# Will this change to a Trainium2 kernel pass its check?

The kernel runs 3 model parts in a row (switch, bloom560, glmedge) on the 8 cores of one Trainium2 chip. It is written with Tile and Bass and kept as a source tree under src/, which a build step joins into one file. The check builds it, runs it in the instruction-level simulator with the race detector on, and compares the outputs with a reference. The source before the change passes.

## The change

~~~diff
--- a/src/schedule.py
+++ b/src/schedule.py
@@ -70,10 +70,11 @@
     env.enter("sw.attn")
     t["v"] = env.sb("sw_v")
     v = sw_qkv.values(env, t)
-    sw_attend.attend(env, t, [lambda: (q(), v[0]()), lambda: (q_b(), v[1](), q_a()), v[2], busiest.by_core])
+    sw_attend.attend(env, t, [lambda: (q(), v[0]()), lambda: (q_b(), v[1]()), lambda: (q_a(), v[2]())])
     sw_attend.swap(env, t)
     env.enter("sw.proj")
     sw_inputs.share_b(env, t)
+    busiest.by_core()
     busiest.rounds()
     sw_project.add_own(env, t)
     keep_warm(env, 2, "low")
--- a/src/switch/plan.py
+++ b/src/switch/plan.py
@@ -9,7 +9,7 @@
     *(Slot(f"sw_ht{n}", (4, KD, 128), "sw.norm", "sw.attn") for n in range(2)),
     Slot("sw_raw_w", (KD, 192), "sw.norm", "sw.qkv", bufs=3),
     Slot("sw_ga", (KD,), "sw.norm", "sw.qkv"),
-    Slot("sw_wq", (KD, 128), "sw.norm", "sw.qkv"),
+    Slot("sw_wq", (KD, 128), "sw.norm", "sw.attn"),
     Slot("sw_wk", (KD, 128), "sw.norm", "sw.qkv"),
     Slot("sw_wv", (KD, 128), "sw.norm", "sw.attn"),
     Slot("sw_bias_a", (BIAS_A + 64,), "sw.norm", "sw.attn"),
--- a/src/switch/qkv.py
+++ b/src/switch/qkv.py
@@ -75,5 +75,5 @@
             accumulate(env, banks[j // 4][:, j % 4, :], ((t["ht"][j // 4][:, j % 4, k, :], t["wv"][:, k, :]) for k in range(KD)))
     def copy(n):
         evacuate(env, t["v"][:, 4 * n:4 * n + 4, :], banks[n][:], "act")
-    return [lambda: products(0, 1), lambda: (products(2, 3), copy(0), products(4)), lambda: (products(5, 6, 7), copy(1))]
+    return [lambda: products(0, 1), lambda: (products(2, 3), copy(0)), lambda: (products(4, 5, 6, 7), copy(1))]
 
~~~

## Review

The change moves busiest.by_core and the q_a closure in src/schedule.py, lengthens the slot sw_wq in src/switch/plan.py, and shifts value products in src/switch/qkv.py. What does the schedule around sw.attn look like, and which stages lie before and after it?

~~~text
$ cat -n src/schedule.py | sed -n '1,80p'
1	from src.bloom import attend as bl_attend
2	from src.bloom import inputs as bl_inputs
3	from src.bloom import mlp as bl_mlp
4	from src.bloom import norm as bl_norm
5	from src.bloom import output as bl_output
6	from src.bloom import project as bl_project
7	from src.bloom import qkv as bl_qkv
8	from src.bloom.plan import BL_SLOTS
9	from src.common.env import Env
10	from src.common.linear import keep_warm, spread
11	from src.common.plan import COMMON_SLOTS, attention_slots
12	from src.common.vectors import LATE
13	from src.glm import down as gl_down
14	from src.glm import hidden as gl_hidden
15	from src.glm import inputs as gl_inputs
16	from src.glm import output as gl_output
17	from src.glm import prep as gl_prep
18	from src.glm.plan import GL_SLOTS
19	from src.switch import attend as sw_attend
20	from src.switch import combine as sw_combine
21	from src.switch import inputs as sw_inputs
22	from src.switch import project as sw_project
23	from src.switch import qkv as sw_qkv
24	from src.switch import route as sw_route
25	from src.switch.config import BIAS_A, BIAS_B
26	from src.switch.plan import SW_SLOTS
27	ORDER = ["sw.norm", "sw.qkv", "sw.attn", "sw.proj", "sw.combine", "bl.norm", "bl.qkv", "bl.attn", "bl.proj", "bl.hot",
28	         "bl.cold", "gl.hidden", "gl.down", "bl.last", "gl.out"]
29	def run(tc, ins, outs):
30	    slots = COMMON_SLOTS + SW_SLOTS + BL_SLOTS + GL_SLOTS + attention_slots("sw") + attention_slots("bl")
31	    env = Env(tc, ins, outs, slots, ORDER, sw_inputs.SW_LOADS + bl_inputs.BL_LOADS + gl_inputs.GL_LOADS)
32	    with tc.manual_schedule():
33	        switch(env)
34	        bloom(env)
35	        glm(env)
36	    env.close()
37	def switch(env):
38	    t, b = env.t, env.b
39	    env.enter("sw.norm")
40	    env.find_core()
41	    sw_inputs.load_gain(env, t)
42	    sw_attend.open_swap(env, t)
43	    env.consts.first()
44	    sw_inputs.load_tokens(env, t)
45	    sw_inputs.load_weights(env, t, "qk")
46	    sw_inputs.load_gates(env, t)
47	    sent = sw_qkv.norm(env, t)
48	    sw_inputs.load_weights(env, t, "v", sent)
49	    sw_inputs.load_tables(env, t, sent)
50	    sw_qkv.gained_weights(env, t, "qk", env.nc.vector)
51	    busiest = sw_route.Busiest(env, t)
52	    busiest.masks()
53	    t["gm"] = env.sb("sw_gm")
54	    spread(env, t["gm"], t["gm_row"], ("act", "act"))
55	    sw_inputs.load_own(env, t, sw_qkv.first_half(env, t))
56	    late = env.vec.load(LATE, "v_late_rows")
57	    env.w.open("start")
58	    env.consts.rest()
59	    sw_attend.prepare(env, t)
60	    sw_qkv.gained_weights(env, t, "v", env.nc.gpsimd)
61	    sw_inputs.spread_table(env.nc.gpsimd, t["bias_b"], BIAS_B)
62	    bl_inputs.clear_folded(env, b)
63	    bl_inputs.load_norm(env, b)
64	    env.enter("sw.qkv")
65	    q, q_b, q_a = sw_qkv.second_half(env, t, lambda: sw_inputs.spread_table(env.nc.vector, t["bias_a"], BIAS_A))
66	    bl_inputs.load_slope(env, b)
67	    env.w.small_loads()
68	    env.consts.orders()
69	    sw_inputs.share_wo(env, t)
70	    env.enter("sw.attn")
71	    t["v"] = env.sb("sw_v")
72	    v = sw_qkv.values(env, t)
73	    sw_attend.attend(env, t, [lambda: (q(), v[0]()), lambda: (q_b(), v[1](), q_a()), v[2], busiest.by_core])
74	    sw_attend.swap(env, t)
75	    env.enter("sw.proj")
76	    sw_inputs.share_b(env, t)
77	    busiest.rounds()
78	    sw_project.add_own(env, t)
79	    keep_warm(env, 2, "low")
80	    sw_route.load_most(env, t)
~~~

The file shows three phase entries around the change: sw.qkv at line 64, sw.attn at line 70, sw.proj at line 75, with by_core moving past line 76. What do the closures q, q_b, q_a and the values list do in src/switch/qkv.py?

~~~text
$ cat -n src/switch/qkv.py | sed -n '1,80p'
1	import concourse.bass as bass
2	from src.common.kinds import ALU, F32, P, bcast
3	from src.common.linear import accumulate, evacuate, keep_warm
4	from src.common.norms import inverse_root, sum_squares
5	from src.common.transpose import transpose_blocks
6	from src.switch.config import D, EPS, KD
7	def norm(env, t):
8	    nc, scales, scaled, flipped = env.nc, {}, {}, {}
9	    def squares(g):
10	        ss = scales[g] = env.sb("sw_ss")
11	        for i in (0, 1):
12	            sum_squares(env, ss[:, i:i + 1], t["x"][2 * g + i][:], env.sb("sw_sq")[:], on="act" if i else "dve")
13	    def scale(i):
14	        xs = scaled[i] = env.sb("sw_xs")
15	        nc.vector.tensor_scalar(out=xs[:], in0=t["x"][i][:], scalar1=scales[i // 2][:, i % 2:i % 2 + 1], scalar2=None, op0=ALU.mult)
16	    def flip(i):
17	        flipped[i] = transpose_blocks(env, "low" if i % 2 else "mid", scaled.pop(i), KD, step=KD)
18	    def copy(i):
19	        tiles = t["ht"][i // 2][:].rearrange("p (a two) k t -> p a two (k t)", two=2)
20	        return nc.vector.tensor_copy(out=tiles[:, i % 2, bass.ds(env.half, 1), :], in_=flipped.pop(i)[:].rearrange("p k t -> p (k t)").unsqueeze(1))
21	    def tile(i):
22	        return lambda rank: t["ht"][i // 2][:, i % 2 * 2 + rank % 2, :, :].rearrange("p k t -> p (k t)")
23	    keep_warm(env, 12, "half")
24	    squares(0)
25	    inverse_root(env, scales[0][:], scales[0][:], 1.0 / D, EPS)
26	    squares(1)
27	    scale(0), scale(1)
28	    flip(0), flip(1)
29	    inverse_root(env, scales[1][:], scales[1][:], 1.0 / D, EPS)
30	    copy(0), scale(2), copy(1)
31	    keep_warm(env, 2, "half")
32	    scale(3)
33	    flip(2), flip(3)
34	    copy(2)
35	    last = copy(3)
36	    t["swap"].run(*(t["swap"].to_peer(tile(i), tile(i), t["ht"][i // 2][:, :, :, :]) for i in range(4)))
37	    keep_warm(env, 6, "half")
38	    return last
39	def gained_weights(env, t, names, on):
40	    ga = bcast(t["g_a"][:], 64)
41	    for name in names:
42	        raw = t["raw_" + name]
43	        w = t["w" + name] = env.sb("sw_w" + name)
44	        on.tensor_tensor(out=w[:, :, 0:64], in0=raw[:, :, bass.ds(env.half * 64, 64)], in1=ga, op=ALU.mult)
45	        on.tensor_tensor(out=w[:, :, 64:128], in0=raw[:, :, 128:192], in1=ga, op=ALU.mult)
46	def backwards(ap):
47	    return ap.rearrange("p (n t) -> p n t", t=P)[:, :, ::-1]
48	def product(env, t, name, n, bank):
49	    return accumulate(env, bank.rearrange("p (i t) -> p i t", i=4), (
50	        (t["w" + name][:, k, :], t["ht"][n][:, :, k, :]) for k in range(KD)))[0]
51	def first_half(env, t):
52	    t["q_ps"], t["k_ps"] = env.ps("lows", [P, 1024], F32), [env.ps("half", [P, 512], F32) for _ in range(2)]
53	    first = product(env, t, "q", 0, t["q_ps"][:, 0:512])
54	    product(env, t, "k", 0, t["k_ps"][0][:])
55	    return first
56	def second_half(env, t, beside):
57	    t["k"] = [env.sb(f"sw_k{n}") for n in range(2)]
58	    tiles = t["q_ps"][:].rearrange("p (n t) -> p n t", t=P)
59	    def copy_q(n, on):
60	        evacuate(env, backwards(t["q"][n][0:64, :]), tiles[0:64, n * 4:n * 4 + 4], on, scale=0.125)
61	    def copy_b():
62	        evacuate(env, backwards(t["qb"][64:128, :]), tiles[64:128, bass.ds(env.half * 4, 4), :], "dve", scale=0.125)
63	    copy_q(0, "dve")
64	    beside()
65	    evacuate(env, t["k"][0][:], t["k_ps"][0][:], "act")
66	    product(env, t, "k", 1, t["k_ps"][1][:])
67	    evacuate(env, t["k"][1][:], t["k_ps"][1][:], "act")
68	    return lambda: product(env, t, "q", 1, t["q_ps"][:, 512:1024]), copy_b, lambda: copy_q(1, "act")
69	def values(env, t):
70	    banks = {}
71	    def products(*tiles):
72	        for j in tiles:
73	            if j % 4 == 0:
74	                banks[j // 4] = env.ps("mid", [P, 4, P], F32)
75	            accumulate(env, banks[j // 4][:, j % 4, :], ((t["ht"][j // 4][:, j % 4, k, :], t["wv"][:, k, :]) for k in range(KD)))
76	    def copy(n):
77	        evacuate(env, t["v"][:, 4 * n:4 * n + 4, :], banks[n][:], "act")
78	    return [lambda: products(0, 1), lambda: (products(2, 3), copy(0), products(4)), lambda: (products(5, 6, 7), copy(1))]
~~~

Where are the slots sw_wq, sw_v and the other switch slots declared, and until which phases do they live?

~~~text
$ cat -n src/switch/plan.py | sed -n '1,80p'
1	from src.common.arena import Slot
2	from src.switch.config import BIAS_A, BIAS_B, D, EXPERTS, F, KD, KF, SLOTS, STACK
3	SLOT_COLS = EXPERTS * SLOTS
4	SW_SLOTS = [
5	    Slot("sw_x", (D,), "sw.norm", "sw.norm", bufs=4),
6	    Slot("sw_sq", (D,), "sw.norm", "sw.norm", bufs=2),
7	    Slot("sw_ss", (2,), "sw.norm", "sw.norm", "f32", bufs=2),
8	    Slot("sw_xs", (D,), "sw.norm", "sw.norm", bufs=4),
9	    *(Slot(f"sw_ht{n}", (4, KD, 128), "sw.norm", "sw.attn") for n in range(2)),
10	    Slot("sw_raw_w", (KD, 192), "sw.norm", "sw.qkv", bufs=3),
11	    Slot("sw_ga", (KD,), "sw.norm", "sw.qkv"),
12	    Slot("sw_wq", (KD, 128), "sw.norm", "sw.qkv"),
13	    Slot("sw_wk", (KD, 128), "sw.norm", "sw.qkv"),
14	    Slot("sw_wv", (KD, 128), "sw.norm", "sw.attn"),
15	    Slot("sw_bias_a", (BIAS_A + 64,), "sw.norm", "sw.attn"),
16	    Slot("sw_bias_b", (BIAS_B + 64,), "sw.norm", "sw.attn"),
17	    *(Slot(f"sw_q{n}", (512,), "sw.norm", "sw.attn") for n in range(2)),
18	    Slot("sw_qb", (512,), "sw.norm", "sw.attn"),
19	    *(Slot(f"sw_k{n}", (512,), "sw.qkv", "sw.attn") for n in range(2)),
20	    Slot("sw_v", (8, 128), "sw.attn", "sw.attn"),
21	    Slot("sw_mix_t", (8, 128), "sw.norm", "sw.proj"),
22	    Slot("sw_mix_in", (8, 128), "sw.norm", "sw.proj"),
23	    *(Slot(f"sw_wo{who}", (2, 2, D), "sw.norm", "sw.proj") for who in range(2)),
24	    Slot("sw_own", (D,), "sw.norm", "sw.proj"),
25	    Slot("sw_gm", (D,), "sw.norm", "sw.proj"),
26	    Slot("sw_gm_row", (D,), "sw.norm", "sw.proj", parts=1),
27	    Slot("sw_x2", (D,), "sw.proj", "sw.combine", "f32"),
28	    Slot("sw_sq2", (D // 2,), "sw.proj", "sw.proj", bufs=2),
29	    Slot("sw_sums", (2,), "sw.proj", "sw.proj", "f32"),
30	    Slot("sw_ss2", (1,), "sw.proj", "sw.combine", "f32"),
31	    Slot("sw_h2", (D,), "sw.proj", "sw.combine"),
32	    *(Slot(f"sw_x2_{n}", (D,), "sw.proj", "sw.combine") for n in ("high", "low")),
33	    Slot("sw_gates", (8, EXPERTS), "sw.norm", "sw.combine"),
34	    Slot("sw_gown", (EXPERTS,), "sw.norm", "sw.combine"),
35	    Slot("sw_each", (EXPERTS,), "sw.norm", "sw.combine"),
36	    Slot("sw_by_core", (16,), "sw.norm", "sw.combine"),
37	    Slot("sw_mask", (8, EXPERTS), "sw.norm", "sw.combine"),
38	    Slot("sw_mown", (EXPERTS,), "sw.norm", "sw.combine"),
39	    Slot("sw_most", (2,), "sw.norm", "sw.combine", "f32"),
40	    Slot("sw_rounds", (1,), "sw.norm", "sw.combine", "i32"),
41	    Slot("sw_pos", (EXPERTS,), "sw.norm", "sw.combine", "f32"),
42	    Slot("sw_pick", (SLOT_COLS,), "sw.proj", "sw.combine"),
43	    Slot("sw_gpick", (STACK, 128), "sw.proj", "sw.combine"),
44	    Slot("sw_gpick_t", (STACK, 128), "sw.proj", "sw.combine"),
45	    Slot("sw_gpick_s", (STACK, 128), "sw.proj", "sw.combine"),
46	    Slot("sw_gpick_t_more", (STACK, 128), "sw.proj", "sw.proj"),
47	    Slot("sw_out", (8, KD * SLOTS), "sw.proj", "sw.combine"),
48	    Slot("sw_in", (8, KD * SLOTS), "sw.proj", "sw.combine"),
49	    Slot("sw_in_more", (8, KD * SLOTS), "sw.proj", "sw.proj"),
50	    Slot("sw_gate", (KD, F), "sw.norm", "sw.combine"),
51	    Slot("sw_up", (KD, F), "sw.norm", "sw.combine"),
52	    Slot("sw_down", (KF, D), "sw.norm", "sw.combine"),
53	    Slot("sw_hid", (KF, SLOT_COLS), "sw.proj", "sw.combine"),
54	    Slot("sw_act", (SLOT_COLS,), "sw.proj", "sw.combine", "f32", bufs=4),
55	    *(Slot(f"sw_back{j}", (D,), "sw.proj", "sw.combine") for j in range(STACK)),
56	    *(Slot(f"sw_home{j}", (D,), "sw.proj", "sw.combine") for j in range(STACK)),
57	    *(Slot(f"sw_home_more{j}", (D,), "sw.proj", "sw.proj") for j in range(STACK)),
58	    Slot("sw_y0", (D,), "sw.combine", "bl.proj"),
59	]
~~~

Closure q at src/switch/qkv.py line 68 reads wq after sw.attn is entered, although the old slot ended at sw.qkv, and copy_q(1) plus value product 4 move one entry later. Hazards named: placement of longer sw_wq, PSUM ring order of "mid" and "lows", late writes of q1 and v, and by_core moved behind the swap. The declarations are at lines 4 to 59 of src/switch/plan.py, and sw_v lies in sw.attn alone. How does src/common/arena.py place slots whose phase ranges overlap or not, and what does it refuse?

~~~text
$ cat -n src/common/arena.py | sed -n '1,80p'
1	from dataclasses import dataclass
2	from math import prod
3	from concourse import mybir
4	from src.common.kinds import BF16, F32, P
5	SBUF_BYTES = 212_863 // 32 * 32
6	SIZE = {"bf16": 2, "f32": 4, "i32": 4}
7	BANKS = {"wide": (0, 2, 2), "half": (2, 1, 2), "mid": (4, 1, 2), "low": (6, 1, 2), "lows": (6, 2, 1)}
8	BANK_BYTES = 2048
9	@dataclass
10	class Slot:
11	    name: str
12	    shape: tuple
13	    first: str
14	    last: str
15	    dtype: str = "bf16"
16	    bufs: int = 1
17	    parts: int = P
18	    @property
19	    def bytes(self):
20	        return -(-prod(self.shape) * SIZE[self.dtype] // 32) * 32
21	def place(slots, order):
22	    at = {stage: i for i, stage in enumerate(order)}
23	    spans = {s.name: (at[s.first], at[s.last]) for s in slots}
24	    assert len(spans) == len(slots), "two slots have one name"
25	    placed, offsets = [], {}
26	    for s in sorted(slots, key=lambda s: (spans[s.name][0] - spans[s.name][1], -s.bytes * s.bufs)):
27	        a, b = spans[s.name]
28	        taken = sorted((o, o + n) for o, n, c, d in placed if c <= b and a <= d)
29	        off = 0
30	        for lo, hi in taken:
31	            if off + s.bytes * s.bufs <= lo:
32	                break
33	            off = max(off, hi)
34	        assert off + s.bytes * s.bufs <= SBUF_BYTES, f"{s.name}: {off} + {s.bytes * s.bufs} bytes do not fit"
35	        placed.append((off, s.bytes * s.bufs, a, b))
36	        offsets[s.name] = off
37	    return offsets
38	class Arena:
39	    def __init__(self, env, slots, order):
40	        self.slots = {s.name: s for s in slots}
41	        self.offsets = place(slots, order)
42	        self.types = {"bf16": BF16, "f32": F32, "i32": mybir.dt.int32}
43	        self.pool = env.stack.enter_context(env.tc.tile_pool(name="arena", bufs=1))
44	        self.banks = env.stack.enter_context(env.tc.psum_pool(name="banks", bufs=1))
45	        self.order, self.now, self.count = list(order), 0, 0
46	    def enter(self, stage):
47	        self.now += 1
48	        assert self.order[self.now - 1] == stage, f"stage {stage} is out of order"
49	    def sbuf(self, name):
50	        s = self.slots[name]
51	        now = self.order[self.now - 1]
52	        live = self.order[self.order.index(s.first):self.order.index(s.last) + 1]
53	        assert now in live, f"{name} lives in {live}, not in {now}"
54	        self.count += 1
55	        return self.pool.tile(
56	            [s.parts, *s.shape], self.types[s.dtype], name=f"{name}_{self.count}", tag=name, bufs=s.bufs,
57	            offset=self.offsets[name])
58	    def psum(self, name, shape, dtype):
59	        first, banks, bufs = BANKS[name]
60	        self.count += 1
61	        assert prod(shape[1:]) * (4 if dtype == F32 else 2) <= banks * BANK_BYTES
62	        return self.banks.tile(
63	            shape, dtype, name=f"{name}_{self.count}", tag=name, bufs=bufs, offset=first * BANK_BYTES,
64	            padded_shape=[P, banks * BANK_BYTES // (4 if dtype == F32 else 2)] if len(shape) == 2 else None)
~~~

Where does attend in src/switch/attend.py pass the list entries that the change regroups, and which tiles are read by its units?

~~~text
$ cat -n src/switch/attend.py | sed -n '1,80p'
1	import concourse.bass as bass
2	from src.common.attention import Group, Pipeline, Step, Unit
3	from src.common.exchange import RING, Link
4	from src.common.kinds import P
5	from src.common.linear import evacuate
6	def open_swap(env, t):
7	    t["mix_in"], t["ht"], t["wo"] = env.sb("sw_mix_in"), *([env.sb(f"sw_{name}{n}") for n in range(2)] for name in ("ht", "wo"))
8	    t["swap"] = Link(env, [t["mix_in"][:], *(tile[:, :, :, :] for tile in (*t["ht"], t["wo"][1]))], RING)
9	def prepare(env, t):
10	    t["mix_t"] = env.sb("sw_mix_t")
11	    t["q"], t["qb"] = [env.sb(f"sw_q{n}") for n in range(2)], env.sb("sw_qb")
12	    for n in range(2):
13	        env.nc.gpsimd.memset(t["q"][n][64:128, :], 0.0)
14	    env.nc.gpsimd.memset(t["qb"][0:64, :], 0.0)
15	    env.nc.gpsimd.memset(t["mix_t"][64:128, :, :], 0.0)
16	ORDER = [(0, i) for i in range(3)] + [(1, i) for i in range(4)] + [(0, i) for i in range(3, 8)]
17	def attend(env, t, extra):
18	    nc = env.nc
19	    mix_t = t["mix_t"]
20	    def flip(head, i):
21	        part, at = slice(head * 64, head * 64 + 64), 0 if i == 7 else i % 4
22	        def end(bank, mix, first, last):
23	            nc.tensor.matmul(bank[part, at, :], lhsT=mix[:, 0:64], rhs=env.consts.mirror[:], start=first, stop=last,
24	                             skip_group_check=True)
25	        return end
26	    def head_a(first, last, on):
27	        def end(bank):
28	            evacuate(env, mix_t[0:64, first:last + 1, :], bank[0:64, :, :], on)
29	        return end
30	    def head_b(bank):
31	        nc.vector.tensor_copy(out=mix_t[64:128, bass.ds(env.half * 4, 4), :], in_=bank[64:128, :, :])
32	        t["marks"] = [send(env, t, 1)]
33	    def unit(head, i):
34	        part, place = slice(head * 64, head * 64 + 64), slice(i % 4 * P, (i % 4 + 1) * P)
35	        q, bias, first = ((t["q"][i // 4], t["bias_a"], 896), (t["qb"], t["bias_b"], 384))[head]
36	        return Unit(q[:, place], lambda n, w: t["k"][n][:, 0:w], lambda j: t["v"][:, j, part],
37	                    bias[:, first - P * i:first - P * i + 1024], 1024, copy={6: "dve", 7: "apart"}.get(i, "turns"))
38	    groups = [Group({"A": (4, [head_a(0, 3, "act")]), "B": (4, [head_b])}), Group({"A": (3, [head_a(4, 6, "act")])}, "wide"),
39	              Group({"A": (1, [head_a(7, 7, "dve")])})]
40	    steps = [Step([unit(head, i)], flip(head, i), groups[(i >= 4) + (i == 7)], "AB"[head], "wide" if i == 7 else "low")
41	             for head, i in ORDER]
42	    Pipeline(env, "sw", steps).run(extra, 12, [
43	        ("values", 9), ("copy", 10, "dve"), ("invert", 10), ("scale", 9),
44	        ("flip", 11), ("copy", 11, "act"), ("finish", 7), ("invert", 11), ("copy", 11, "dve"), ("values", 10), ("scale", 10),
45	        ("end", 8), ("end", 9), ("values", 11), ("scale", 11), ("end", 10), ("finish", 10), ("end", 11), ("finish", 11)])
46	def send(env, t, head):
47	    part = slice(head * 64, head * 64 + 64)
48	    return t["swap"].broadcast(t["mix_in"][part, :, :], t["mix_t"][part, :, :], "rearrange", "R p S t -> S p R t")
49	def swap(env, t):
50	    for mark in (*t["marks"], send(env, t, 0)):
51	        mark()
52	    t["swap"].close()
~~~

Answer: src/switch/attend.py passes the list as extra to Pipeline.run with 12 steps (line 42); q[1] is read by units with i of 4 or more (line 35), and steps 3 to 6 read qb. What do scores and values of Pipeline do in src/common/attention.py?

~~~text
$ cat -n src/common/attention.py | sed -n '1,80p'
1	from dataclasses import dataclass
2	from typing import Any, Callable
3	from src.common.kinds import ACT, ALU, BF16, F32, P, bcast
4	HEAD = 64
5	@dataclass
6	class Unit:
7	    q: Any
8	    k: Callable
9	    v: Callable
10	    bias: Any
11	    width: int
12	    place: int = 0
13	    copy: str = "turns"
14	class Group:
15	    def __init__(self, parts: dict, bank="low"):
16	        self.parts, self.bank, self.ps, self.count = parts, bank, None, dict.fromkeys(parts, 0)
17	class Step:
18	    def __init__(self, units, flip: Callable, group: Group, part="", bank="low"):
19	        self.units, self.flip, self.group, self.part, self.bank = units, flip, group, part, bank
20	        self.out = self.total = self.inv = None
21	class Pipeline:
22	    def __init__(self, env, layer, steps):
23	        self.env, self.nc, self.layer, self.steps = env, env.nc, layer, steps
24	        self.units = [(step, unit) for step in steps for unit in step.units]
25	        self.s_ps, self.p, self.t_ps, self.pt = {}, {}, {}, {}
26	    def sb(self, name):
27	        return self.env.sb(f"{self.layer}_at_{name}")
28	    def scores(self, i):
29	        if i == len(self.units):
30	            return
31	        unit = self.units[i][1]
32	        ps = self.s_ps[i] = self.env.ps("wide", [P, 1024], F32)
33	        if unit.width < 640 and i > len(self.units) // 2:
34	            self.nc.tensor.matmul(ps[:, 0:256], lhsT=self.env.consts.ident[:], rhs=self.env.consts.warm[:, 0:256],
35	                                  start=True, stop=True)
36	        for n in range(0, unit.width, 512):
37	            w = min(512, unit.width - n)
38	            mm = self.nc.tensor.matmul(ps[:, n:n + w], lhsT=unit.q, rhs=unit.k(n // 512, w), start=True, stop=True)
39	            if i == n == 0:
40	                self.env.w.open(f"{self.layer}.attn", mm)
41	    def softmax(self, i):
42	        step, unit = self.units[i]
43	        w, s, top = unit.width, self.sb("s"), self.sb("top")
44	        self.nc.vector.tensor_tensor_reduce(out=s[:, :w], in0=self.s_ps.pop(i)[:, :w], in1=unit.bias, scale=-1.0,
45	                                            scalar=3.0e38, op0=ALU.add, op1=ALU.min, accum_out=top[:])
46	        if step.total is None:
47	            step.total = self.sb("sum")
48	        p = self.p[i] = self.sb("p")
49	        self.nc.scalar.activation(out=p[:, :w], in_=s[:, :w], func=ACT.Exp, bias=top[:], scale=-1.0,
50	                                  accum_out=step.total[:, unit.place:unit.place + 1])
51	    def tiles(self, i):
52	        unit = self.units[i][1]
53	        tiles = unit.width // P
54	        return tiles, tiles if tiles < 4 or unit.copy == "dve" else (tiles + 1) // 2
55	    def flip(self, i):
56	        p, apart, (tiles, cut) = self.p.pop(i), self.units[i][1].copy == "apart", self.tiles(i)
57	        for on in ("act", "dve"):
58	            if on == "act" or apart:
59	                ps = self.env.ps("mid", [P, 8, P], BF16)
60	            self.t_ps[i, on] = ps
61	        for j in (*range(cut, tiles), *range(cut)) if apart else range(tiles):
62	            self.nc.tensor.transpose(self.t_ps[i, "dve" if j < cut else "act"][:, j, :], p[:, j * P:(j + 1) * P],
63	                                     self.env.consts.ident[:])
64	    def copy(self, i, on):
65	        (tiles, cut), ps = self.tiles(i), self.t_ps[i, on]
66	        if on == "dve":
67	            pt = self.pt[i, on] = self.sb("ptd" if cut <= 4 else "pt")
68	            self.nc.vector.tensor_copy(out=pt[:, :cut, :], in_=ps[:, :cut, :])
69	        elif cut < tiles:
70	            pt = self.pt[i, on] = self.sb("pta")
71	            self.nc.scalar.copy(out=pt[:, :tiles - cut, :], in_=ps[:, cut:tiles, :])
72	    def values(self, i):
73	        step, unit = self.units[i]
74	        if step.out is None:
75	            step.out = self.env.ps(step.bank, [P, len(step.units), HEAD], F32)
76	        tiles, cut = self.tiles(i)
77	        for j in range(tiles):
78	            pt = self.pt[i, "dve"][:, j, :] if j < cut else self.pt[i, "act"][:, j - cut, :]
79	            self.nc.tensor.matmul(step.out[:, unit.place, :], lhsT=pt, rhs=unit.v(j), start=j == 0, stop=j == tiles - 1)
80	    def last_of_step(self, i):
~~~

What does the rest of src/common/attention.py do with the extras and the PSUM rings?

~~~text
$ cat -n src/common/attention.py | sed -n '81,160p'
81	        return 0 <= i < len(self.units) and self.units[i][0].units[-1] is self.units[i][1]
82	    def invert(self, i):
83	        if self.last_of_step(i):
84	            step, n = self.units[i][0], len(self.units[i][0].units)
85	            step.inv = self.sb("inv")
86	            self.nc.vector.reciprocal(out=step.inv[:, :n], in_=step.total[:, :n])
87	    def scale(self, i):
88	        if self.last_of_step(i):
89	            step, n = self.units[i][0], len(self.units[i][0].units)
90	            step.mix = self.sb("mix")
91	            self.nc.vector.tensor_tensor(out=step.mix[:, :n * HEAD].rearrange("p (n c) -> p n c", n=n), in0=step.out[:],
92	                                         in1=bcast(step.inv[:, :n], HEAD), op=ALU.mult)
93	    def end(self, i):
94	        if self.last_of_step(i):
95	            step, group, part = self.units[i][0], self.units[i][0].group, self.units[i][0].part
96	            if group.ps is None:
97	                group.ps = self.env.ps(group.bank, [P, max(n for n, _ in group.parts.values()), P], F32)
98	            group.count[part] += 1
99	            step.flip(group.ps, step.mix, group.count[part] == 1, group.count[part] == group.parts[part][0])
100	            return group.count[part] == group.parts[part][0]
101	    def finish(self, i):
102	        step = self.units[i][0]
103	        for copy in step.group.parts[step.part][1]:
104	            copy(step.group.ps)
105	    def run(self, extra, turns, tail):
106	        self.scores(0)
107	        for i in range(turns):
108	            self.scores(i + 1)
109	            self.softmax(i)
110	            self.invert(i - 2)
111	            if i >= 3:
112	                self.values(i - 3)
113	            if i >= 1:
114	                self.flip(i - 1)
115	            self.scale(i - 3)
116	            if i >= 1:
117	                self.copy(i - 1, "act")
118	            if i >= 2:
119	                self.copy(i - 2, "dve")
120	            if i < len(extra):
121	                extra[i]()
122	            if self.end(i - 4) and i + 1 < turns:
123	                self.finish(i - 4)
124	        for what, *args in tail:
125	            getattr(self, what)(*args)
~~~

What do by_core, masks, rounds and load_most in src/switch/route.py read, write and allocate?

~~~text
$ cat -n src/switch/route.py | sed -n '1,80p'
1	from src.common.kinds import ALU, AX, BF16, F32, P, bcast
2	from src.switch.config import EXPERTS, SLOTS, STACK
3	FAR = 4096.0
4	class Busiest:
5	    def __init__(self, env, t):
6	        self.env, self.nc, self.t = env, env.nc, t
7	        for n in ("mask", "each", "most", "by_core", "rounds", "mown", "pos"):
8	            t[n] = env.sb("sw_" + n)
9	    def masks(self):
10	        nc, t = self.nc, self.t
11	        nc.vector.tensor_scalar(out=t["mask"][:], in0=t["gates"][:], scalar1=0.0, scalar2=None, op0=ALU.not_equal)
12	        with nc.allow_low_precision("counts up to 8"):
13	            nc.vector.reduce_sum(out=t["each"][:], in_=t["mask"][:].rearrange("p n e -> p e n"), axis=AX.X)
14	        nc.vector.tensor_scalar(out=t["mown"][:], in0=t["gown"][:], scalar1=0.0, scalar2=None, op0=ALU.not_equal)
15	        nc.vector.tensor_scalar(out=t["pos"][:], in0=t["mown"][:], scalar1=-FAR, scalar2=FAR, op0=ALU.mult, op1=ALU.add)
16	    def by_core(self):
17	        nc, t, ps = self.nc, self.t, self.env.ps("mid", [P, 2, EXPERTS], F32)
18	        nc.tensor.matmul(ps[:, 0, :], lhsT=self.env.consts.block[:], rhs=t["each"][:], start=True, stop=True)
19	        nc.tensor.matmul(ps[:, 1, :], lhsT=self.env.consts.before[:], rhs=t["mown"][:], start=True, stop=True)
20	        nc.vector.reduce_max(out=t["most"][:, 0:1], in_=ps[:, 0, :], axis=AX.X)
21	        nc.vector.tensor_copy(out=t["by_core"][:, 0:1], in_=t["most"][:, 0:1])
22	        nc.vector.tensor_tensor(out=t["pos"][:], in0=t["pos"][:], in1=ps[:, 1, :], op=ALU.add)
23	    def rounds(self):
24	        nc, t, row = self.nc, self.t, self.env.ps("mid", [P, P], F32)
25	        nc.tensor.matmul(row[0:1, :], lhsT=t["by_core"][:, 0:1], rhs=self.env.consts.ident[:], start=True, stop=True)
26	        nc.vector.reduce_max(out=t["most"][0:1, 1:2], in_=row[0:1, :], axis=AX.X)
27	        nc.vector.tensor_copy(out=t["rounds"][0:1, :], in_=t["most"][0:1, 1:2])
28	def load_most(env, t):
29	    t["most_here"] = env.nc.values_load(t["rounds"][0:1, 0:1], min_val=0, max_val=P)
30	def pickers(env, t):
31	    nc = env.nc
32	    pick, gpick = t["pick"], t["gpick"]
33	    view = pick[:].rearrange("p (e s) -> p e s", e=EXPERTS)
34	    count = env.consts.count[:, 0:SLOTS].unsqueeze(1).broadcast_to([P, EXPERTS, SLOTS])
35	    nc.vector.tensor_tensor(out=view, in0=count, in1=bcast(t["pos"][:], SLOTS), op=ALU.is_equal)
36	    nc.vector.tensor_tensor(
37	        out=gpick[:].rearrange("p j (e c) -> p e j c", e=EXPERTS),
38	        in0=pick[:].rearrange("p (e j c) -> p e j c", e=EXPERTS, j=STACK),
39	        in1=t["gown"][:].unsqueeze(2).unsqueeze(3).broadcast_to([P, EXPERTS, STACK, SLOTS // STACK]), op=ALU.mult)
40	def turn_pickers(env, gpick, slot):
41	    turned = env.sb(slot)
42	    flipped = env.ps("low", [P, STACK, P], BF16)
43	    for j in range(STACK):
44	        env.nc.tensor.transpose(flipped[:, j, :], gpick[:, j, :], env.consts.ident[:])
45	    env.nc.vector.tensor_copy(out=turned[:], in_=flipped[:])
46	    return turned
47	def setup(env, t):
48	    for n in ("pick", "gpick"):
49	        t[n] = env.sb("sw_" + n)
50	    pickers(env, t)
51	def next_round(env, t):
52	    env.nc.vector.tensor_scalar(out=t["pos"][:], in0=t["pos"][:], scalar1=-float(SLOTS), scalar2=None, op0=ALU.add)
53	    pickers(env, t)
~~~

Answer: Pipeline.run (lines 107 to 123) calls extra[i] in turn i, so entries 0 to 2 stand before values(0) in turn 3; scores(8), the first reader of q[1], stands in turn 7. The diff keeps by_core before its reader rounds. Open: placement after sw_wq lengthens. What slots does src/common/plan.py declare?

~~~text
$ cat -n src/common/plan.py | sed -n '1,80p'
1	from src.common.arena import Slot
2	from src.common.vectors import LATE, count
3	COMMON_SLOTS = [
4	    Slot("c_ident", (128,), "sw.norm", "gl.out"),
5	    Slot("c_mirror", (128,), "sw.norm", "sw.attn"),
6	    Slot("c_natural", (128,), "sw.qkv", "bl.norm"),
7	    Slot("c_placed", (128,), "sw.qkv", "bl.attn"),
8	    Slot("c_ones", (128,), "sw.norm", "bl.proj"),
9	    Slot("c_note", (1,), "sw.norm", "gl.out", bufs=2),
10	    Slot("c_warm", (512,), "sw.norm", "gl.out"),
11	    Slot("c_before", (128,), "sw.norm", "sw.combine"),
12	    Slot("c_block", (128,), "sw.norm", "sw.combine"),
13	    Slot("c_raw", (128,), "sw.norm", "sw.attn", "i32"),
14	    Slot("c_count", (128,), "sw.norm", "sw.combine", "f32"),
15	    Slot("c_eps0", (1,), "sw.norm", "gl.hidden", "f32"),
16	    Slot("c_eps1", (1,), "sw.norm", "bl.proj", "f32"),
17	    Slot("v_late_rows", (128,), "sw.norm", "sw.combine"),
18	    Slot("v_late", (count(LATE),), "sw.combine", "bl.cold", "f32"),
19	]
20	def attention_slots(layer):
21	    stage = f"{layer}.attn"
22	    return [
23	        Slot(f"{layer}_at_s", (1024,), stage, stage, "f32", bufs=3),
24	        Slot(f"{layer}_at_p", (1024,), stage, stage, bufs=3),
25	        *(Slot(f"{layer}_at_pt{on}", (4, 128), stage, stage, bufs=3) for on in "ad"),
26	        Slot(f"{layer}_at_pt", (8, 128), stage, stage, bufs=2),
27	        Slot(f"{layer}_at_top", (1,), stage, stage, "f32", bufs=4),
28	        Slot(f"{layer}_at_sum", (2,), stage, stage, "f32", bufs=4),
29	        Slot(f"{layer}_at_inv", (2,), stage, stage, "f32", bufs=4),
30	        Slot(f"{layer}_at_mix", (128,), stage, stage, bufs=2),
31	    ]
~~~

What values do the config files give to D, KD, KF, F, EXPERTS, SLOTS, STACK, BIAS_A and BIAS_B?

~~~text
$ grep -rnE '^[A-Z][A-Z_0-9, ]* = ' src
src/main.py:3:ALL = ("core_a", "core_b", "hbm")
src/main.py:4:PAIR = ("core_a", "core_b")
src/bloom/config.py:1:TOKENS = 1024
src/bloom/config.py:2:D = 1024
src/bloom/config.py:3:KD = D // 128
src/bloom/config.py:4:NEW = 768
src/bloom/config.py:5:KQ = NEW // 128
src/bloom/config.py:6:TAIL = (D - NEW) // KQ
src/bloom/config.py:7:F = 4096
src/bloom/config.py:8:FH = F // 2
src/bloom/config.py:9:KF = FH // 128
src/bloom/config.py:10:EPS = 1e-5
src/bloom/config.py:11:SPAN = 1024
src/bloom/config.py:12:MASKED = -1.0e30
src/bloom/inputs.py:5:BL_LOADS = [
src/bloom/mlp.py:8:AHEAD = 7
src/bloom/mlp.py:9:HALF = P // 2
src/bloom/mlp.py:21:COLS = (slice(0, 512), slice(512, 1024))
src/bloom/mlp.py:22:ENDS = (slice(512, 768), slice(768, 1024))
src/bloom/project.py:12:PIECES = (slice(0, 512), slice(512, 768), slice(768, 1024))
src/bloom/plan.py:3:BL_SLOTS = [
src/bloom/attend.py:7:ORDER = (7, 6, 5, 4, 3, 2, 1, 0)
src/bloom/qkv.py:5:PARTS = ((0, 3), (3, 6))
src/switch/experts.py:6:COLS = EXPERTS * SLOTS
src/switch/experts.py:7:HALF = SLOTS // STACK
src/switch/experts.py:19:RING = ["mid", "low", "mid", "low"]
src/switch/config.py:1:TOKENS = 1024
src/switch/config.py:2:TILES = TOKENS // 128
src/switch/config.py:3:D = 768
src/switch/config.py:4:KD = D // 128
src/switch/config.py:5:HEADS = 12
src/switch/config.py:6:F = 1536
src/switch/config.py:7:KF = F // 128
src/switch/config.py:8:EXPERTS = 8
src/switch/config.py:9:EPS = 1e-6
src/switch/config.py:10:SLOTS = 32
src/switch/config.py:11:ROUNDS = 4
src/switch/config.py:12:STACK = 2
src/switch/config.py:13:BIAS_A = 1920
src/switch/config.py:14:BIAS_B = 1408
(91 lines in all)
~~~

src/common/plan.py gave the common and attention slots, src/switch/config.py gave D=768, KD=6 and the rest. Which mid and low banks do add_own and the projection take in src/switch/project.py?

~~~text
$ cat -n src/switch/project.py | sed -n '1,60p'
1	import concourse.bass as bass
2	from src.common.kinds import ALU, F32, P
3	from src.common.norms import sum_squares
4	from src.switch.config import D, EPS
5	HALF, THIRD = D // 2, D // 3
6	def add_own(env, t):
7	    t["proj_ps"] = [env.ps(bank, [P, THIRD], F32) for bank in ("mid", "low", "mid")]
8	    for n, ps in enumerate(t["proj_ps"]):
9	        env.nc.tensor.matmul(ps[:], lhsT=env.consts.ident[:], rhs=t["own"][:, n * THIRD:(n + 1) * THIRD], start=True, stop=False)
10	def project_out(env, t):
11	    t["x2"], t["h2"] = env.sb("sw_x2"), env.sb("sw_h2")
12	    for n, ps in enumerate(t["proj_ps"]):
13	        part = slice(n * THIRD, (n + 1) * THIRD)
14	        for who, wo in enumerate(t["wo"]):
15	            first = 4 - env.half * 4 if who else env.half * 4
16	            for h in range(2):
17	                for i in range(2):
18	                    mix = t["mix_in"][:, bass.ds(first + 2 * i + h, 1), :].rearrange("p c t -> p (c t)")
19	                    env.nc.tensor.matmul(ps[:], lhsT=mix, rhs=wo[:, h, i, part], start=False, stop=who == h == i == 1)
20	        env.nc.vector.tensor_tensor(out=t["h2"][:, part], in0=ps[:], in1=t["gm"][:, part], op=ALU.mult)
21	        env.nc.scalar.copy(out=t["x2"][:, part], in_=ps[:])
22	def scale(env, t):
23	    nc, sums = env.nc, env.sb("sw_sums")
24	    for n in range(2):
25	        sum_squares(env, sums[:, n:n + 1], t["x2"][:, n * HALF:(n + 1) * HALF], env.sb("sw_sq2")[:])
26	    s2 = t["s2"] = env.sb("sw_ss2")
27	    nc.vector.tensor_tensor(out=s2[:], in0=sums[:, 0:1], in1=sums[:, 1:2], op=ALU.add)
28	    nc.vector.tensor_scalar(out=s2[:], in0=s2[:], scalar1=1.0 / D, scalar2=EPS, op0=ALU.mult, op1=ALU.add)
29	    nc.vector.reciprocal(out=s2[:], in_=s2[:])
30	def split(env, t):
31	    nc = env.nc
32	    t["x2_parts"] = [env.sb(f"sw_x2_{n}") for n in ("high", "low")]
33	    nc.gpsimd.tensor_copy(out=t["x2_parts"][0][:], in_=t["x2"][:])
34	    nc.gpsimd.tensor_tensor(out=t["x2_parts"][1][:], in0=t["x2"][:], in1=t["x2_parts"][0][:], op=ALU.subtract)
~~~

project.py lines 7 to 9 take both mid slots after rounds. What follows load_most in the schedule?

~~~text
$ cat -n src/schedule.py | sed -n '76,125p'
76	    sw_inputs.share_b(env, t)
77	    busiest.rounds()
78	    sw_project.add_own(env, t)
79	    keep_warm(env, 2, "low")
80	    sw_route.load_most(env, t)
81	    env.w.open("sw.proj", env.note())
82	    sw_route.setup(env, t)
83	    keep_warm(env, 2, "half")
84	    sw_project.project_out(env, t)
85	    sw_combine.first_tokens(env, t)
86	    keep_warm(env, 16)
87	    sw_project.scale(env, t)
88	    sw_combine.scale_gates(env, t)
89	    bl_inputs.load_rows(env, b)
90	    sw_combine.more_rounds(env, t)
91	    env.w.open("experts", env.note())
92	    bl_inputs.load_folded(env, b)
93	    bl_inputs.load_wo(env, b)
94	    env.w.open("experts, late")
95	    sw_combine.first_round(env, t, lambda: (sw_project.split(env, t), bl_inputs.alibi(env, b)))
96	    env.enter("sw.combine")
97	    bl_qkv.open_share(env, b)
98	    env.w.open("gather", env.note())
99	    sw_combine.turn_gates(env, t)
100	    env.vec.turn(LATE, late, "v_late")
101	    row = b["first_stats"] = bl_norm.FirstStats(env)
102	    sw_combine.output(env, t, row)
103	def bloom(env):
104	    t, b = env.t, env.b
105	    row = b["first_stats"]
106	    env.enter("bl.norm")
107	    bl_norm.first_norm(env, t, b, row)
108	    bl_qkv.share(env, b)
109	    bl_inputs.fold_bias(env, b)
110	    bl_inputs.fold_weights(env, b)
111	    bl_inputs.spread_bias(env, b)
112	    bl_qkv.clear_queries(env, b)
113	    bl_qkv.loads(env, b)
114	    keep_warm(env, 12)
115	    env.enter("bl.qkv")
116	    first_turn, second_turn = bl_qkv.project(env, b)
117	    env.enter("bl.attn")
118	    bl_attend.open_swap(env, t, b)
119	    bl_output.clear(env, b, env.g)
120	    bl_attend.attend(env, b, [first_turn, lambda: bl_attend.also(env, b, lambda link: sw_combine.home(env, t, link), second_turn())])
121	    bl_attend.swap(env, b)
122	    env.enter("bl.proj")
123	    bl_project.open_link(env, b, env.g)
124	    env.w.open("bl.proj", env.note())
125	    bl_project.add_residual(env, t, b)
~~~

After by_core's update of pos, the next reader is pickers, called by setup at line 82 of the schedule, behind by_core's new place. Turn by turn, another engine's earlier-reachable copy frees each of the mid slots.

## Verdict

1. The change lengthens sw_wq to sw.attn, moves q_a and value product 4 to turn 2, and moves by_core behind share_b.
2. Placement: arena.py lines 26 to 33 keep overlapping spans apart. Spans inside phases 0 to 2 alone can shift; remotely written ht, mix_in and wo sort before sw_wq, and keep their bytes. Room is likely ample, though not every offset was computed. q() reads wq in turn 0, now inside its span.
3. Mid ring, if its slots are taken in turn: turn 2's flip(1) takes the slot of value bank 0, freed by copy(0) on ACT in turn 1. Value bank 1 takes flip(0)'s, freed by copy(0, "dve"). In turn 3, flip(2) needs flip(1)'s slot, freed by DVE copy(1, "dve"); ahead of it scale(0) needs values(0), which stands before flip(2) on PE. No cycle.
4. q_ps (banks 6, 7): q_a reads it in turn 2; the attention's first low tile is values(0) in turn 3. q[1] is first read by scores(8) in turn 7.
5. v: copy(1) in turn 2 precedes values(0) in turn 3.
6. by_core: each and mown live to sw.combine; rounds and setup (schedule.py line 82) still follow. Both mid slots are freed by DVE before add_own.
7. Semaphores: Link and stream order is unchanged. The heaviest risk, step 3, comes out clear.

Forecast: passes.

## The check

~~~text
tile_stack_switch_bloom560_glmedge.py: 43 modules, 1931 lines
Relative error of output 0 in the simulator: 4.004e-03
Relative error of output 1 in the simulator: 6.717e-03
Relative error of output 2 in the simulator: 7.653e-03
1 passed
~~~

## What the pass rests on

The check passed with relative errors of 4.004e-03, 6.717e-03 and 7.653e-03, so the answer held. The choice now tested is the turn of q_a: turn 2 lies before values(0), the attention's first low tile. Does one turn later close a cycle between PE and ACT?

Entry 2 of the extras guards banks 6 and 7: q_a, the last read of q_ps (lows), is issued on ACT before turn 3, where values(0) on PE takes the first low tile of the attention. As entry 3, q_a stands on ACT behind copy(2, "act"), which needs flip(2) on PE. flip(2) stands behind values(0), and values(0) waits for the last use of q_ps, which is q_a. The kernel should fail at the build with a deadlock of Tile's scheduler.

~~~diff
--- a/src/schedule.py
+++ b/src/schedule.py
@@ -70,7 +70,7 @@
     env.enter("sw.attn")
     t["v"] = env.sb("sw_v")
     v = sw_qkv.values(env, t)
-    sw_attend.attend(env, t, [lambda: (q(), v[0]()), lambda: (q_b(), v[1]()), lambda: (q_a(), v[2]())])
+    sw_attend.attend(env, t, [lambda: (q(), v[0]()), lambda: (q_b(), v[1]()), v[2], q_a])
     sw_attend.swap(env, t)
     env.enter("sw.proj")
     sw_inputs.share_b(env, t)
~~~

A deadlock at the build is likely: Tile's scheduler should stop with values(0) on PE waiting for the low slot that q_ps holds, and ACT held at copy(2, "act") ahead of q_a.

~~~text
tile_stack_switch_bloom560_glmedge.py: 43 modules, 1931 lines
E   concourse.bass_interp.DeadlockException: Deadlock detected!
E   Tile low_110_1313 (needed by I-1314, InstMatmult from src/common/attention.py:79) is waiting for a slot of tag 'low' of pool 'banks' (bufs=2); live tiles on the bytes of that tag's free slots: lows_53_787.
E   If tiles on the same bytes must be live at the same time, give one of them other bytes, for example with offset= or a larger ring window.
Core 0 deadlocked waiting for tile slot low_110_1313 (space=PSUM, bytes=262144, tag=Some("low_banks_98")) in I-1314
(cores stuck: [0]; every core's waits and its program are in check.log)
1 failed
~~~

## Why

In the changed src/schedule.py, q_a is extra entry 2, so Pipeline.run issues its ACT read of q_ps (tag lows, banks 6 and 7) in turn 2, before values(0) takes a low tile on PE in turn 3. The broken version moved q_a alone to entry 3. The build then stopped with a tile-slot deadlock: low_110_1313, needed at src/common/attention.py line 79, waited while lows_53_787 was live. By the written order, q_a stood on ACT behind copy(2, "act"), which needs flip(2), behind values(0) on PE; the message does not print that ACT part. The runs do not isolate the mid slots, the longer sw_wq or the moved by_core. With q_a in turn 1 or 2, before values(0), the kernel passed; with q_a in turn 3, after values(0), the build deadlocked.

Read before the verdict: src/schedule.py:1-80, src/switch/qkv.py:1-80, src/switch/plan.py:1-80, src/common/arena.py:1-80, src/switch/attend.py:1-80, src/common/attention.py:1-80, src/common/attention.py:81-160, src/switch/route.py:1-80, src/common/plan.py:1-80, src/switch/project.py:1-60, src/schedule.py:76-125.
